# Will this change to a Trainium2 kernel pass its check?

The kernel runs 3 model parts in a row (ast, owsm, falcon3) on the 8 cores of one Trainium2 chip. It is written with Tile and Bass and kept as a source tree under src/, which a build step joins into one file. The check builds it, runs it in the instruction-level simulator with the race detector on, and compares the outputs with a reference. The source before the change passes.

## The change

~~~diff
--- a/src/ast/config.py
+++ b/src/ast/config.py
@@ -1,7 +1,7 @@
 LAYERS, D, KT, FF = 2, 768, 6, 3072
 Q, HALF = 320, 40
 Q_TILES = ((0, 107), (107, 107), (214, 106))
-LOADS = [("a0down1", "a1up4"), ("in2", "out1")]
+LOADS = [("a0down4", "a1down2"), ("in1", "merge3")]
 EXCHANGES = ["gather_a0", "scatter_a0", "gather_a1", "scatter_a1", "y0"]
 TURN_BANKS, OUT_BANKS, BACK_BANKS, UP_BANKS, BIAS_BANK, WARM_BANK = (4, 5), (0, 1), (4, 5), (2, 3, 6, 7), 7, 6
 WARM_NORM, WARM_GATHER, WARM_SCATTER, WARM_FEED = 10, (7, 2), 6, 5
--- a/src/ast/layer.py
+++ b/src/ast/layer.py
@@ -2,12 +2,12 @@
 from src.ast.config import LOADS
 def run(s, l, x, after, others):
     got = norm.attention(s, l, x, after)
-    s.stream.allow(LOADS[l][0], got)
+    s.stream.allow(LOADS[l][0], s.exchange.left(f"gather_a{l}"))
     others[0]()
     folded, biases = project.prepare(s, l)
     ready = project.keys_and_queries(s, l, got, folded, biases)
     arrived = attend.run(s, l, ready, project.relay(s, got))
-    s.stream.allow(LOADS[l][1], arrived)
+    s.stream.allow(LOADS[l][1], s.exchange.left(f"scatter_a{l}"))
     others[1]()
     out = output.run(s, l, arrived)
     return feed.run(s, l, out, others[2])
--- a/src/common/exchange.py
+++ b/src/common/exchange.py
@@ -14,6 +14,8 @@
         return self._send(name, out, in_, after, {"repeat": pattern})
     def scatter(self, name, out, in_, pattern, after):
         return self._send(name, out, in_, after, {"rearrange": pattern})
+    def left(self, name):
+        return self.sent[name], self.sent[name].n
     def settle(self):
         self.s.pool.wait(*[(e, e.n) for e in (*self.sent.values(), *self.got.values()) if e.n])
 
--- a/src/common/setup.py
+++ b/src/common/setup.py
@@ -18,6 +18,7 @@
     s.cols = [Columns(s, s.act, 0, ast_plan.columns(ins), ast_plan.BIAS16)]
     s.qrows = Rows(s, "qrows", s.sp, ast_plan.projection_rows(ins) + owsm_plan.projection_rows(ins), consts.fill(s, s.dve, "qrows"))
     s.rows = Rows(s, "rows", s.sp, ast_plan.rows(ins) + owsm_plan.rows(ins), consts.fill(s, s.pool, "rows"))
+    s.stream.allow("a0oB")
     return [x.all()]
 def rest(s):
     nc, a, ins = s.nc, s.a, s.ins
--- a/src/common/stream.py
+++ b/src/common/stream.py
@@ -1,6 +1,6 @@
 from src.common import arena
 from src.common.order import Loads
-LANES, SHORT = 3, 256
+LANES, SHORT = 3, 512
 class Piece:
     def __init__(self, name, shape, parts, late=False):
         self.name, self.shape, self.parts, self.late = name, shape, parts, late
--- a/src/owsm/config.py
+++ b/src/owsm/config.py
@@ -1,7 +1,7 @@
 D, KT, XT = 1024, 8, 6
 TAPS, MERGE_TAPS = 5, 3
 WIN, EDGE = 82, 3
-LOADS = ("mdown2", "fdown1")
+LOADS = ("mdown2", "fdown3")
 EXCHANGES = ["gather_o", "edges", "scatter_o"]
 TURN_BANKS, UNIT_BANKS, GATE_BANKS, UNIT_TURN_BANKS, BIAS_BANK = (4, 5), (2, 3), (0, 1), (6, 7), 7
 CONV_BANKS, LOC_BANKS, ATT_BANKS, MERGE_BANKS = (0, 1), (2, 3), (4, 5), ((6, 7), (0, 1))
--- a/src/owsm/layer.py
+++ b/src/owsm/layer.py
@@ -2,7 +2,7 @@
 from src.owsm.config import LOADS
 def attention(s, after, clean, y0):
     got, hloc = norm.run(s, after)
-    s.stream.allow(LOADS[0], got)
+    s.stream.allow(LOADS[0], s.exchange.left("gather_o"))
     x_ready = norm.residual(s, after)
     folded, biases = project.prepare(s)
     cleared = project.clear(s)
@@ -16,7 +16,7 @@
     s.dve.wait(clean, s.toeplitz)
     extended = []
     arrived = attend.run(s, ready, relayed, {6: lambda: extended.append(edges.extend(s, edges_got))})
-    s.stream.allow(LOADS[1], arrived)
+    s.stream.allow(LOADS[1], s.exchange.left("scatter_o"))
     y0.arrive()
     return arrived, extended[0], x_ready
 def branches(s, arrived, extended, x_ready, taps):
--- a/src/schedule.py
+++ b/src/schedule.py
@@ -72,7 +72,6 @@
             mark = owsm_layer.branches(s, *marks, made)
         with section(s, "hidden", [y1.done()]):
             got = falcon_norm.send(s, mark)
-            s.stream.allow("fdown3", got)
             y1.send([got])
             res = down.residual(s, y1.rows, y1.got)
             hid = hidden.run(s, falcon_norm.gain(s, got))
~~~

## Review

The diff changes SHORT and the arguments of stream.allow in src/common/stream.py and its callers. This look reads the whole of that file from the hunk at line 3: what does allow do with a piece name and a mark, and what does SHORT decide?

~~~text
$ cat -n src/common/stream.py | sed -n '1,70p'
1	from src.common import arena
2	from src.common.order import Loads
3	LANES, SHORT = 3, 256
4	class Piece:
5	    def __init__(self, name, shape, parts, late=False):
6	        self.name, self.shape, self.parts, self.late = name, shape, parts, late
7	        self.bytes = arena.size(shape, arena.BF)
8	class Stream:
9	    def __init__(self, tc, sp, pe, touch, pieces):
10	        self.nc, self.sp, self.pe, self.touch, self.pieces = tc.nc, sp, pe, touch, pieces
11	        self.lanes = [Loads(tc, f"lane{i}") for i in range(LANES)]
12	        self.index = {p.name: i for i, p in enumerate(pieces)}
13	        self.next, self.limit, self.gates, self.marks, self.used, self.tile, self.landed = 0, 0, {}, {}, [], {}, {}
14	        at, live = arena.RING, []
15	        for i, p in enumerate(pieces):
16	            if at + p.bytes > arena.END:
17	                at = arena.RING
18	            p.at, at = at, at + p.bytes
19	            p.need = max((j + 1 for j, q in live if q.at < p.at + p.bytes and p.at < q.at + q.bytes), default=0)
20	            live = [(j, q) for j, q in live if j >= p.need] + [(i, p)]
21	    def allow(self, last, *marks):
22	        self.gates[self.limit] = marks
23	        self.limit = self.index[last] + 1
24	        self.run()
25	    def run(self):
26	        while self.next < self.limit and self.pieces[self.next].need <= len(self.used):
27	            p, lane = self.pieces[self.next], self.lanes[self.next % LANES]
28	            self.sp.wait(lane.all(), *self.gates.pop(self.next, ()), *self.used[p.need - 1:p.need] if p.need else ())
29	            t = self.tile[p.name] = self.touch(self.nc.alloc_sbuf_tensor_at("w_" + p.name, p.shape, arena.BF, offset=p.at))
30	            for where, src in p.parts:
31	                for at in range(0, src.shape[-1], SHORT):
32	                    c = slice(at, min(at + SHORT, src.shape[-1]))
33	                    lane.start(self.nc.sync.dma_start(out=t[where][..., c], in_=src[..., c]))
34	            self.landed[p.name] = lane.all()
35	            self.next += 1
36	    def get(self, name, *lines):
37	        for line in lines or (self.pe,):
38	            line.wait(self.landed[name])
39	        return self.touch(self.tile[name])
40	    def done(self, name, mark):
41	        last = self.index[name]
42	        for i in range(len(self.used), last + 1):
43	            if i == last or not self.pieces[i].late:
44	                self.marks.setdefault(i, mark)
45	        while len(self.used) in self.marks:
46	            self.used.append(max([self.marks[len(self.used)], *self.used[-1:]], key=lambda m: m[1]))
47	        self.run()
~~~

stream.py showed that allow at lines 21-24 hangs the marks on the piece at the old limit, and that SHORT at lines 31-33 caps the width of each sync DMA, counted by lane.start on a Loads from src.common.order. Line 2 points to order.py: how does Loads count a start, and what does all return?

~~~text
$ cat -n src/common/order.py | sed -n '1,70p'
1	class Line:
2	    def __init__(self, tc, eng, name):
3	        self.eng, self.sem, self.n, self.seen = eng, tc.alloc_semaphore(name), 0, {}
4	    def step(self, inst):
5	        inst.then_inc(self.sem, 1)
6	        self.n += 1
7	        return self, self.n
8	    def last(self):
9	        return self, self.n
10	    def wait(self, *marks):
11	        for by, n in marks:
12	            if n > self.seen.get(by, 0):
13	                self.eng.wait_ge(by.sem, n)
14	                self.seen[by] = n
15	class Loads:
16	    def __init__(self, tc, name):
17	        self.sem, self.n = tc.alloc_semaphore(name), 0
18	    def start(self, dma):
19	        dma.then_inc(self.sem, 16)
20	        self.n += 16
21	    def all(self):
22	        return self, self.n
23	class Arrival:
24	    def __init__(self, handle):
25	        self.handle, self.sem, self.n = handle, handle.sem, 0
26	    def add(self, n):
27	        self.n += n
28	        return self, self.n
29	class Credits:
30	    def __init__(self):
31	        self.users = {}
32	    def take(self, *lines, of):
33	        for name in of:
34	            marks = self.users.pop(name, ())
35	            for line in lines:
36	                line.wait(*marks)
37	    def give(self, name, *marks):
38	        self.users[name] = [*self.users.get(name, ()), *marks]
~~~

order.py lines 15-22 count 16 per DMA whatever its width, so fewer parts under SHORT 512 lower both sides alike; lines 10-14 turn a mark into wait_ge with a per-engine memory of the largest count seen. The diff adds left at line 17 of src/common/exchange.py: what does self.sent count, and when is it raised?

~~~text
$ cat -n src/common/exchange.py | sed -n '1,40p'
1	from src.common.order import Arrival
2	CORES = [list(range(8))]
3	class Exchange:
4	    def __init__(self, s, handle, names):
5	        self.s, self.cc = s, handle
6	        self.got = {n: Arrival(handle.sems[2 * i]) for i, n in enumerate(names)}
7	        self.sent = {n: Arrival(handle.sems[2 * i + 1]) for i, n in enumerate(names)}
8	    def _send(self, name, out, in_, after, how):
9	        nc, got, sent = self.s.nc, self.got[name], self.sent[name]
10	        self.s.pool.wait(*after)
11	        inc = self.cc.remote_dma_broadcast_einops(out, in_, remote_sem=got.handle, local_sem=sent.handle, **how)
12	        return got.add(inc), sent.add(nc.gpsimd.remote_dma_broadcast_local_sem_inc)
13	    def gather(self, name, out, in_, pattern, after):
14	        return self._send(name, out, in_, after, {"repeat": pattern})
15	    def scatter(self, name, out, in_, pattern, after):
16	        return self._send(name, out, in_, after, {"rearrange": pattern})
17	    def settle(self):
18	        self.s.pool.wait(*[(e, e.n) for e in (*self.sent.values(), *self.got.values()) if e.n])
~~~

The diff changes the marks and names of stream.allow and adds calls of exchange.left. This look lists the callers and the sources of the order: where over src/ are allow, Stream, the pieces, RING and exchange used?

~~~text
$ grep -rnE 'stream\.allow|Stream\(|Piece\(|stream\.done|stream\.run|RING|arena\.END|\.left\(|exchange\.(gather|scatter)|Exchange\(|EXCHANGES' src
src/schedule.py:25:        self.got, gone = self.s.exchange.gather(self.name, self.rows[:, :], self.s.a["y_bf"][0:T, 0:self.width], "R t d -> S (R t) d", after)
src/schedule.py:60:    names = ast_config.EXCHANGES + owsm_config.EXCHANGES + falcon_config.EXCHANGES
src/schedule.py:63:        s.exchange = Exchange(s, handle, names)
src/schedule.py:65:        s.stream = Stream(tc, s.sp, s.pe, a.touch, pieces)
src/schedule.py:75:            s.stream.allow("fdown3", got)
src/common/arena.py:37:RING = OWSM_END
src/common/stream.py:14:        at, live = arena.RING, []
src/common/stream.py:16:            if at + p.bytes > arena.END:
src/common/stream.py:17:                at = arena.RING
src/common/setup.py:12:    s.stream.allow("a0qkv")
src/owsm/norm.py:19:    got, sent = s.exchange.gather("gather_o", a["hall"][:], a["xmine"][:, 0:XT * T], "R p f -> S p R f", copied)
src/owsm/config.py:5:EXCHANGES = ["gather_o", "edges", "scatter_o"]
src/owsm/output.py:13:        s.stream.done(f"oo{i}", mark)
src/owsm/edges.py:19:    return s.exchange.gather("edges", a["edges"][:, 1:9], a["edge"][:], "R p s e -> S p R s e", [mark])[0]
src/owsm/layer.py:5:    s.stream.allow(LOADS[0], got)
src/owsm/layer.py:19:    s.stream.allow(LOADS[1], arrived)
src/owsm/mlp.py:37:        s.stream.done(f"mup{i}", mark)
src/owsm/project.py:72:            s.stream.done("oqkv", used)
src/owsm/unit.py:17:        s.stream.done(f"in{2 + i}", mark)
src/owsm/unit.py:25:        s.stream.done(f"in{i}", mark)
src/owsm/merge.py:35:                s.stream.done(f"{weights}{k // 4}", s.pe.step(mm))
src/owsm/merge.py:39:    s.stream.done(f"{weights}{order[-1] // 4}", product.mark)
src/owsm/plan.py:6:    return [Piece(f"{name}{i}", [128, 8, 512], [(ALL, src[:, :, 512 * i:512 * i + 512])]) for i in order]
src/owsm/plan.py:9:    return [Piece(f"{name}{i}", [128, 4, 1024], [(ALL, src[:, i])]) for i in order]
src/owsm/plan.py:12:    return ([Piece("oqkv", [128, 3, 8, 128], qkv, late=True)] + by_columns(ins, "in", "in", (2, 3, 0, 1)) + by_columns(ins, "out", "out", range(2))
src/owsm/attend.py:26:    return s.exchange.scatter("scatter_o", recv, windows, "R p s t -> s p R t", [s.dve.last()])[0]
src/owsm/local.py:25:        s.stream.done(f"out{i}", mark)
src/ast/norm.py:20:    got, sent = s.exchange.gather(f"gather_a{l}", a["hall"][:], a["xmine"][:, 0:KT * T], "R p f -> S p R f", marks)
src/ast/config.py:5:EXCHANGES = ["gather_a0", "scatter_a0", "gather_a1", "scatter_a1", "y0"]
src/ast/output.py:14:    s.stream.done(f"a{l}oB", product.mark)
src/ast/layer.py:5:    s.stream.allow(LOADS[l][0], got)
src/ast/layer.py:10:    s.stream.allow(LOADS[l][1], arrived)
src/ast/feed.py:23:        s.stream.done(f"a{l}up{(TILES * i + TILES) // 4 - 1}", mark)
src/ast/feed.py:37:                s.stream.done(f"a{l}down{k // 4}", s.pe.step(mm))
src/ast/feed.py:41:    s.stream.done(f"a{l}down5", product.mark)
src/ast/project.py:77:            s.stream.done(f"a{self.l}qkv", used)
src/ast/plan.py:8:        out.append(Piece(f"a{l}qkv", [128, KT, 576], parts))
src/ast/plan.py:10:        out.append(Piece(f"a{l}oA", [128, 4, D], [(ALL, wo[0:128])]))
src/ast/plan.py:11:        out.append(Piece(f"a{l}oB", [128, 4, D], [(slice(64, 128), wo[128:192])]))
src/ast/plan.py:13:        out += [Piece(f"a{l}up{i}", [128, KT, 512], [(ALL, up[:, :, 512 * i:512 * i + 512])]) for i in range(6)]
(51 lines in all)
~~~

exchange.py lines 6-12 showed sent and got counts that rise at issue by the local increment and by inc, and the callers list named src/owsm/plan.py and src/ast/plan.py among the makers of pieces. This look asks in what order the owsm pieces stand and which are late.

~~~text
$ cat -n src/owsm/plan.py | sed -n '1,40p'
1	from src.common.stream import Piece
2	from src.owsm.config import MERGE_TAPS, TAPS
3	ALL = slice(None)
4	def by_columns(ins, name, key, order):
5	    src = ins["owsm_w_" + key][:, :].rearrange("(k p) n -> p k n", p=128)
6	    return [Piece(f"{name}{i}", [128, 8, 512], [(ALL, src[:, :, 512 * i:512 * i + 512])]) for i in order]
7	def by_rows(ins, name, key, order):
8	    src = ins["owsm_w_" + key][:, :].rearrange("(i k p) n -> p i k n", p=128, k=4)
9	    return [Piece(f"{name}{i}", [128, 4, 1024], [(ALL, src[:, i])]) for i in order]
10	def pieces(ins):
11	    qkv = [((ALL, i), ins["owsm_w_" + n][:, :].rearrange("(k p) n -> p k n", p=128)) for i, n in enumerate("qkv")]
12	    return ([Piece("oqkv", [128, 3, 8, 128], qkv, late=True)] + by_columns(ins, "in", "in", (2, 3, 0, 1)) + by_columns(ins, "out", "out", range(2))
13	            + by_columns(ins, "oo", "o", range(2)) + by_rows(ins, "merge", "merge", (2, 3, 0, 1)) + by_columns(ins, "mup", "mup", range(4))
14	            + by_rows(ins, "mdown", "mdown", range(4)))
15	def rows(ins):
16	    out, r = [], 10
17	    for n in ("in", "mup", "o", "out", "merge", "mdown"):
18	        src = ins["owsm_b_" + n][:].rearrange("(r f) -> r f", f=1024)
19	        out.append((r, ["b_" + n], src.shape[0], src, 0))
20	        r += src.shape[0]
21	    return out
22	def projection_rows(ins):
23	    return [(2, ["b_" + n], 1, ins["owsm_b_" + n][:].rearrange("(r f) -> r f", r=1), 128 * i) for i, n in enumerate("qkv")]
24	def columns(ins):
25	    return [([n], ins["owsm_" + n][:].rearrange("(k f) -> k f", f=128)) for n in ("g_a", "b_a", "g_g", "b_g", "g_s", "b_s", "g_m", "b_m")]
26	BIAS16 = ("b_a", 8)
27	def taps(ins):
28	    return [([f"tap{j}" for j in range(TAPS)], ins["owsm_taps"][:, :].rearrange("j (k f) -> (j k) f", f=128))]
29	def merge_taps(ins):
30	    return [([f"mtap{j}" for j in range(MERGE_TAPS)], ins["owsm_merge_taps"][:, :].rearrange("j (k f) -> (j k) f", f=128))]
~~~

The callers list placed ast pieces at lines 8-13 of src/ast/plan.py. This look asks in what order and size the ast pieces stand, and which of them are late.

~~~text
$ cat -n src/ast/plan.py | sed -n '1,40p'
1	from src.ast.config import D, FF, KT, LAYERS
2	from src.common.stream import Piece
3	ALL = slice(None)
4	def pieces(ins):
5	    out = []
6	    for l in range(LAYERS):
7	        parts = [((ALL, ALL, slice(192 * i, 192 * i + 192)), ins["ast_w_" + n][l].rearrange("(k p) n -> p k n", p=128)) for i, n in enumerate("qkv")]
8	        out.append(Piece(f"a{l}qkv", [128, KT, 576], parts))
9	        wo = ins["ast_w_o"][l].rearrange("(g r) n -> r g n", g=4)
10	        out.append(Piece(f"a{l}oA", [128, 4, D], [(ALL, wo[0:128])]))
11	        out.append(Piece(f"a{l}oB", [128, 4, D], [(slice(64, 128), wo[128:192])]))
12	        up = ins["ast_w_up"][l].rearrange("(k p) n -> p k n", p=128)
13	        out += [Piece(f"a{l}up{i}", [128, KT, 512], [(ALL, up[:, :, 512 * i:512 * i + 512])]) for i in range(6)]
14	        down = ins["ast_w_down"][l].rearrange("(i k p) n -> p i k n", p=128, k=4)
15	        out += [Piece(f"a{l}down{i}", [128, 4, D], [(ALL, down[:, i])]) for i in range(6)]
16	    return out
17	def names(n):
18	    return [f"a{l}b_{n}" for l in range(LAYERS)]
19	def rows(ins):
20	    up = ins["ast_b_up"][:, :].rearrange("l (r f) -> (l r) f", f=1024)
21	    return [(0, names("up"), FF // 1024, up, 0), (6, names("o"), 1, ins["ast_b_o"][:, :], 0), (8, names("down"), 1, ins["ast_b_down"][:, :], 0)]
22	def projection_rows(ins):
23	    return [(0, names(n), 1, ins["ast_b_" + n][:, :], 192 * i) for i, n in enumerate("qkv")]
24	def columns(ins):
25	    return [([f"a{l}{n}" for l in range(LAYERS)], ins["ast_" + n][:, :].rearrange("l (k f) -> (l k) f", f=128)) for n in ("g_a", "b_a", "g_m", "b_m")]
26	BIAS16 = ("a0b_a", LAYERS * KT)
~~~

The callers list showed src/schedule.py lines 60-75 building the exchange and the stream and calling allow for fdown3. This look asks how the pieces are joined, in what order the layers run, and when setup comes.

~~~text
$ cat -n src/schedule.py | sed -n '1,80p'
1	from src.ast import config as ast_config
2	from src.ast import layer as ast_layer
3	from src.ast import plan as ast_plan
4	from src.common import setup
5	from src.common.arena import BF, T
6	from src.common.exchange import CORES, Exchange
7	from src.common.section import section
8	from src.common.state import State
9	from src.common.stream import Stream
10	from src.falcon3 import config as falcon_config
11	from src.falcon3 import down, hidden
12	from src.falcon3 import norm as falcon_norm
13	from src.falcon3 import plan as falcon_plan
14	from src.owsm import config as owsm_config
15	from src.owsm import edges
16	from src.owsm import layer as owsm_layer
17	from src.owsm import plan as owsm_plan
18	from src.owsm import positions
19	from src.owsm import taps
20	class Result:
21	    def __init__(self, s, name, width):
22	        self.s, self.name, self.width = s, name, width
23	        self.rows, self.home = s.nc.dram_tensor(name, [640, width], BF), s.tc.alloc_semaphore(name + "_home")
24	    def send(self, after):
25	        self.got, gone = self.s.exchange.gather(self.name, self.rows[:, :], self.s.a["y_bf"][0:T, 0:self.width], "R t d -> S (R t) d", after)
26	        self.s.free.give("y_bf", gone)
27	    def arrive(self):
28	        self.s.pool.wait(self.got)
29	        self.s.nc.gpsimd.drain().then_inc(self.home, 1)
30	    def done(self):
31	        return self.home, 1, [self.rows[:, :]]
32	    def store(self, out):
33	        for i in range(2):
34	            c = slice(self.width // 2 * i, self.width // 2 * (i + 1))
35	            self.s.nc.sync.dma_start(out=out[:, c], in_=self.rows[:, c])
36	def ast(s):
37	    marks, x = setup.begin(s), s.a["y_bf"][0:T, 0:768]
38	    clean, made, hankel = [], [], []
39	    def columns():
40	        for i, c in enumerate(s.cols[1:]):
41	            c.turn(s.ident, ast_config.TURN_BANKS[i])
42	        clean.append(edges.clear(s))
43	    def diagonals(l):
44	        if l == 0:
45	            hankel.append(positions.load(s))
46	        made.append(taps.build(s, l, ast_config.LAYERS))
47	    def bias():
48	        s.toeplitz = positions.flip(s, hankel[0])
49	    def nothing():
50	        pass
51	    for l in range(ast_config.LAYERS):
52	        others = [bias if l else lambda: setup.rest(s), nothing if l else columns, lambda: diagonals(l)]
53	        marks = ast_layer.run(s, l, x, marks, others)
54	        x = s.a["x"][0:T, 0:768]
55	    return marks, made[-1], clean[0]
56	def run(tc, ins, outs):
57	    s = State(tc, ins, outs)
58	    nc, a = s.nc, s.a
59	    y0, y1 = Result(s, "y0", 768), Result(s, "y1", 1024)
60	    names = ast_config.EXCHANGES + owsm_config.EXCHANGES + falcon_config.EXCHANGES
61	    shared = [a[n][:] for n in ("hall", "recv", "edges", "fall", "fgot", "fout")] + [y0.rows[:, :], y1.rows[:, :]]
62	    with nc.allow_low_precision("bf16 matmul operands"), tc.collective(replica_groups=CORES, shared_outs=shared, sems=2 * len(names)) as handle:
63	        s.exchange = Exchange(s, handle, names)
64	        pieces = ast_plan.pieces(ins) + owsm_plan.pieces(ins) + falcon_plan.pieces(ins)
65	        s.stream = Stream(tc, s.sp, s.pe, a.touch, pieces)
66	        with section(s, "ast"):
67	            mark, made, clean = ast(s)
68	        with section(s, "owsm", [y0.done()]):
69	            marks = owsm_layer.attention(s, mark, clean, y0)
70	        y0.store(outs[0])
71	        with section(s, "branches"):
72	            mark = owsm_layer.branches(s, *marks, made)
73	        with section(s, "hidden", [y1.done()]):
74	            got = falcon_norm.send(s, mark)
75	            s.stream.allow("fdown3", got)
76	            y1.send([got])
77	            res = down.residual(s, y1.rows, y1.got)
78	            hid = hidden.run(s, falcon_norm.gain(s, got))
79	            y1.arrive()
80	        y1.store(outs[1])
~~~

stream.py lines 14-19 place pieces from arena.RING to arena.END, and the callers list put RING at line 37 of src/common/arena.py as OWSM_END. This look asks what lies in the ring's bytes besides the pieces.

~~~text
$ cat -n src/common/arena.py | sed -n '1,70p'
1	from concourse import mybir
2	BF, F32 = mybir.dt.bfloat16, mybir.dt.float32
3	BASE, END = 16512, 229344
4	P, T, C = 128, 80, 8
5	def size(shape, dtype):
6	    n = 1
7	    for d in shape[1:]:
8	        n *= d
9	    return -(-n * (2 if dtype == BF else 4) // 32) * 32
10	def plan(entries, at):
11	    out = {}
12	    for name, shape, dtype in entries:
13	        out[name] = (at, shape, dtype)
14	        at += size(shape, dtype)
15	    return out, at
16	FIXED, AT = plan([
17	    ("ident", [P, P], BF), ("flip", [P, P], BF), ("cols", [P, 384], F32), ("cols16", [P, 32], BF), ("rows", [P, 1024], BF), ("qrows", [P, 640], BF),
18	    ("stats", [P, 64], F32), ("small", [P, 64], F32), ("roots", [P, 16], BF), ("rootb", [P, 2, 320], BF), ("biases", [P, 16], F32), ("x", [P, 1024], F32), ("y_bf", [P, 1024], BF),
19	    ("xhat", [P, 1024], BF), ("xmine", [P, 8 * T], BF), ("hmine", [P, 8, T], BF), ("yt", [P, 8, T], BF), ("hall", [P, C, 6 * T], BF), ("send", [P, 672], BF),
20	    ("recv", [P, C * 84], BF), ("vrow", [P, 192], BF), ("hidt", [P, 24, T], BF), ("spare", [P, 640], BF),
21	], BASE)
22	ATTEND, ATTEND_END = plan([
23	    ("hallk", [P, 6, C * T], BF), ("qt", [P, 2, 640], BF), ("kt", [P, 2, 640], BF), ("v", [P, 5, 192], BF), ("prob", [P, 3, 640], BF), ("probt", [P, 2, 5, P], BF),
24	], AT)
25	OWSM, OWSM_END = plan([
26	    ("hloc", [P, 8, T], BF), ("aext", [P, 8, 82], BF), ("uext", [P, 8, 86], BF), ("edge", [P, 2, 40], BF), ("edges", [P, 10, 2, 40], BF),
27	    ("valid", [P, 96], BF), ("pick", [P, 2, 96], BF), ("gated", [P, 8, 82], BF), ("pair", [P, 16, 82], BF), ("merged", [P, 16, T], BF),
28	    ("taps", [P, 40, P], BF), ("mtaps", [P, 48, P], BF),
29	], ATTEND_END)
30	OVER = [
31	    plan([("raw", [P, 2, P], F32)], FIXED["hidt"][0]), plan([("u32", [P, 1024], F32)], FIXED["hidt"][0]), plan([("biased", [P, 2, 640], F32)], FIXED["hidt"][0]),
32	    plan([("mixn", [P, 672], BF)], FIXED["send"][0]), plan([("toeplitz", [P, 2, 1152], BF)], OWSM["pair"][0]), plan([("hankel", [P, 2, 1152], BF)], OWSM["mtaps"][0] + 7680),
33	    plan([("stage", [P, 3, P], BF)], OWSM["gated"][0]),
34	    plan([("fall", [P, C, 8 * T], BF), ("fh", [P, 16, 96], BF), ("fsilu", [P, 2, 384], F32), ("fhid", [P, 8, 96], BF)], ATTEND["hallk"][0]),
35	    plan([("fpart", [P, 2048], BF), ("fgot", [P, C, 256], BF), ("fres", [P, 256], BF), ("ffin", [P, 256], BF), ("fout", [P, C, 256], BF)], OWSM["taps"][0]),
36	]
37	RING = OWSM_END
38	PLAN = FIXED | ATTEND | OWSM
39	for over, _ in OVER:
40	    PLAN = PLAN | over
41	assert FIXED["hidt"][0] + size([P, 1280], F32) <= AT and OVER[-2][1] <= ATTEND_END and OVER[-1][1] <= OWSM_END
42	class Arena:
43	    def __init__(self, tc):
44	        self.nc = tc.nc
45	        self.slab = self.nc.alloc_sbuf_tensor("arena", [P, (END - self.nc.sbuf_base) // 2 - 64], BF)
46	        self.psum = self.nc.alloc_psum_tensor("banks", [P, 8, 512], F32)
47	        self.t = {name: self.nc.alloc_sbuf_tensor_at(name, shape, dtype, offset=at) for name, (at, shape, dtype) in PLAN.items()}
48	        self.touched = {}
49	    def __getitem__(self, name):
50	        return self.touch(self.t[name])
51	    def touch(self, tensor):
52	        return self.touched.setdefault(tensor.name, tensor)
53	    def bank(self, b, width, n=1):
54	        return self.psum[:, b:b + n, 0:width] if n > 1 else self.psum[:, b, 0:width]
55	    def bank_bf(self, b, width):
56	        return self.psum[:, b, 0:width // 2].bitcast(BF)
~~~

The plans gave the piece order, and arena.py lines 16-37 give nothing but the pieces after OWSM_END; the list above stopped at 40 of 51 lines. schedule.py opens sections and stream.py line 29 touches tiles. Hazards: a piece loaded in another section, a done mark before the last read, a lost SP wait, a blocked queue. What do section, touched and the done callers do?

~~~text
$ grep -rnE 'touched|stream\.(get|done)\(|late=|Piece\(f"f|tile_critical|fdown|by_(rows|columns)\(ins, "f|s\.sp\b' src
src/schedule.py:65:        s.stream = Stream(tc, s.sp, s.pe, a.touch, pieces)
src/schedule.py:75:            s.stream.allow("fdown3", got)
src/schedule.py:82:            s.sp.wait(down.finish(s, down.run(s, hid), res))
src/common/section.py:4:    end, done, s.a.touched = s.tc.alloc_semaphore("end_" + name), {}, {}
src/common/section.py:5:    with s.tc.tile_critical(name=name, done=done):
src/common/section.py:12:        done[(end, len(lines))] = [t[:] for t in (*s.a.touched.values(), s.a.psum)]
src/common/arena.py:48:        self.touched = {}
src/common/arena.py:52:        return self.touched.setdefault(tensor.name, tensor)
src/common/stream.py:5:    def __init__(self, name, shape, parts, late=False):
src/common/setup.py:19:    s.qrows = Rows(s, "qrows", s.sp, ast_plan.projection_rows(ins) + owsm_plan.projection_rows(ins), consts.fill(s, s.dve, "qrows"))
src/common/setup.py:20:    s.rows = Rows(s, "rows", s.sp, ast_plan.rows(ins) + owsm_plan.rows(ins), consts.fill(s, s.pool, "rows"))
src/common/setup.py:29:    for line in (s.pe, s.pool, s.sp):
src/owsm/config.py:4:LOADS = ("mdown2", "fdown1")
src/owsm/output.py:11:        w = s.stream.get(f"oo{i}")
src/owsm/output.py:13:        s.stream.done(f"oo{i}", mark)
src/owsm/mlp.py:35:        w = s.stream.get(f"mup{i}")
src/owsm/mlp.py:37:        s.stream.done(f"mup{i}", mark)
src/owsm/project.py:8:    nc, v, w = s.nc, s.dve, s.stream.get("oqkv", s.pe, s.dve)
src/owsm/project.py:26:    nc, a, pe, w = s.nc, s.a, s.pe, s.stream.get("oqkv")
src/owsm/project.py:59:        (b, j0, n), w = ((6, 0, 4), (7, 4, 1))[i], s.stream.get("oqkv")
src/owsm/project.py:72:            s.stream.done("oqkv", used)
src/owsm/unit.py:11:        w = s.stream.get(f"in{2 + i}")
src/owsm/unit.py:17:        s.stream.done(f"in{2 + i}", mark)
src/owsm/unit.py:22:        w = s.stream.get(f"in{i}")
src/owsm/unit.py:25:        s.stream.done(f"in{i}", mark)
src/owsm/merge.py:31:        w, rhs = s.stream.get(f"{weights}{k // 4}"), lhs[:, k, :]
src/owsm/merge.py:35:                s.stream.done(f"{weights}{k // 4}", s.pe.step(mm))
src/owsm/merge.py:39:    s.stream.done(f"{weights}{order[-1] // 4}", product.mark)
src/owsm/plan.py:12:    return ([Piece("oqkv", [128, 3, 8, 128], qkv, late=True)] + by_columns(ins, "in", "in", (2, 3, 0, 1)) + by_columns(ins, "out", "out", range(2))
src/owsm/local.py:21:        w = s.stream.get(f"out{i}")
src/owsm/local.py:25:        s.stream.done(f"out{i}", mark)
src/ast/output.py:7:    wa, wb = s.stream.get(f"a{l}oA"), s.stream.get(f"a{l}oB")
src/ast/output.py:14:    s.stream.done(f"a{l}oB", product.mark)
src/ast/feed.py:21:            return s.stream.get(f"a{l}up{m // 4}")[:, k, 128 * (m % 4):128 * (m % 4) + 128]
src/ast/feed.py:23:        s.stream.done(f"a{l}up{(TILES * i + TILES) // 4 - 1}", mark)
src/ast/feed.py:31:        w, rhs = s.stream.get(f"a{l}down{k // 4}"), a["hidt"][:, k, :]
src/ast/feed.py:37:                s.stream.done(f"a{l}down{k // 4}", s.pe.step(mm))
src/ast/feed.py:41:    s.stream.done(f"a{l}down5", product.mark)
src/ast/project.py:11:    w = s.stream.get(f"a{l}qkv", s.pe, s.dve)
src/ast/project.py:21:    nc, a, pe, w = s.nc, s.a, s.pe, s.stream.get(f"a{l}qkv")
(49 lines in all)
~~~

The grep showed section.py lines 4-12 opening a tile_critical with a fresh touched map and an end semaphore, and late on the oqkv piece; its 49 matches were cut at 40, so the falcon3 callers stay unseen. This look asks what a section orders, which decides pieces that are now loaded one section earlier.

~~~text
$ cat -n src/common/section.py | sed -n '1,20p'
1	from contextlib import contextmanager
2	@contextmanager
3	def section(s, name, others=()):
4	    end, done, s.a.touched = s.tc.alloc_semaphore("end_" + name), {}, {}
5	    with s.tc.tile_critical(name=name, done=done):
6	        yield
7	        lines = (s.pe, s.act, s.dve, s.pool)
8	        for line in lines:
9	            line.eng.drain().then_inc(end, 1)
10	        for sem, value, tensors in others:
11	            done[(sem, value)] = list(tensors)
12	        done[(end, len(lines))] = [t[:] for t in (*s.a.touched.values(), s.a.psum)]
~~~

The earlier list was cut before falcon3 and before the scatter of src/ast/attend.py, which left(f"scatter_a{l}") of the diff reads. This look asks for the falcon3 pieces and their get lines: which piece order do fdown2 and fdown3 have?

~~~text
$ grep -rnE 'Piece|stream|by_|range\(|LATE|late|s\.sp|def |scatter\(' src/falcon3
src/falcon3/down.py:6:def run(s, hid):
src/falcon3/down.py:9:    def product(c, k):
src/falcon3/down.py:10:        w = s.stream.get(f"fdown{k // 2}")
src/falcon3/down.py:13:    for k in range(4):
src/falcon3/down.py:14:        for c in range(4):
src/falcon3/down.py:18:    for c in range(4):
src/falcon3/down.py:19:        for k in range(4, HID):
src/falcon3/down.py:24:    return s.exchange.scatter("scatter_f", a["fgot"][0:N], a["fpart"][0:N], "R t (S c) -> S t R c", sent)[0]
src/falcon3/down.py:25:def residual(s, y1, got):
src/falcon3/down.py:27:    s.sp.wait(got)
src/falcon3/down.py:28:    loads.start(s.nc.sync.dma_start(out=s.a["fres"][0:N], in_=y1[FIRST:FIRST + N, bass.ds((s.core(s.sp) % 4) * 256, 256)]))
src/falcon3/down.py:30:def finish(s, got, res):
src/falcon3/down.py:37:    for r in range(8):
src/falcon3/norm.py:7:def send(s, after):
src/falcon3/norm.py:16:    marks = [s.dve.step(nc.vector.tensor_scalar(a["xhat"][0:T, 512 * i:512 * i + 512], y[:, 512 * i:512 * i + 512], norm.col(s, SUM + 1), None, ALU.mult)) for i in range(2)]
src/falcon3/norm.py:20:    copied = s.dve.step(nc.vector.tensor_copy(a["xmine"][:].rearrange("p (t k) -> p t k", k=XT), ps.rearrange("p k t -> p t k")))
src/falcon3/norm.py:25:def gain(s, got):
src/falcon3/norm.py:27:    tokens = a["fall"][:].rearrange("p c (t k) -> p (c t) k", k=XT)[:, FIRST:FIRST + N, :]
src/falcon3/norm.py:30:    for k in range(KT):
src/falcon3/mlp.py:7:def normed(s):
src/falcon3/mlp.py:17:def hidden(s):
src/falcon3/mlp.py:19:    for k in range(16):
src/falcon3/mlp.py:21:    for i in range(2):
src/falcon3/mlp.py:23:        for m in range(4):
src/falcon3/mlp.py:25:                w, c = s.stream[f"{n}{2 * i + m // 2}"], 128 * (m % 2)
src/falcon3/mlp.py:26:                matmul.chain(nc, bank[:, N * m:N * m + N], [(w[:, k, c:c + 128], a["fh"][:, k, :]) for k in range(16)])
src/falcon3/mlp.py:28:        nc.vector.tensor_tensor(a["fhid"][:, 4 * i:4 * i + 4, :].rearrange("p m t -> p (m t)"), a["fsilu"][:, i], u, ALU.mult)
src/falcon3/mlp.py:29:def down(s, y1):
src/falcon3/mlp.py:31:    for c in range(4):
src/falcon3/mlp.py:32:        pairs = [(a["fhid"][:, k, :], s.stream[f"fdown{k // 2}"][:, k % 2, 512 * c:512 * c + 512]) for k in range(8)]
src/falcon3/mlp.py:39:    nc.sync.dma_start(out=s.outs[2][:, :], in_=a["fout"][0:N].rearrange("t r c -> t (r c)"))
src/falcon3/plan.py:1:from src.common.stream import Piece
src/falcon3/plan.py:3:def pieces(ins):
src/falcon3/plan.py:5:    for i in range(4):
src/falcon3/plan.py:7:            src = ins["falcon3_w_" + n][:, :].rearrange("(k p) n -> p k n", p=128)
src/falcon3/plan.py:8:            out.append(Piece(f"{n}{i}", [128, 16, 256], [(ALL, src[:, :, 256 * i:256 * i + 256])]))
src/falcon3/plan.py:9:    src = ins["falcon3_w_down"][:, :].rearrange("(i k p) n -> p i k n", p=128, k=2)
src/falcon3/plan.py:10:    return out + [Piece(f"fdown{i}", [128, 2, 2048], [(ALL, src[:, i])]) for i in range(4)]
src/falcon3/plan.py:11:def columns(ins):
src/falcon3/plan.py:12:    return [(["fg"], ins["falcon3_g_m"][:].rearrange("(k f) -> k f", f=128))]
(46 lines in all)
~~~

section.py lines 7-12 drain pe, act, dve and pool, with sp absent; falcon3/plan.py lines 5-10 put fdown0 to fdown3 last, but only down.py's get was shown. By arena sizes fdown2 and fdown3 lie over mdown0 and mdown1, and lost the gate on got. merge.py from the callers list holds their marks: does each mark follow the last read of its piece?

~~~text
$ cat -n src/owsm/merge.py | sed -n '1,45p'
1	from src.common.arena import T
2	from src.common.tokens import Product
3	from src.owsm.config import BACK_BANKS, KT, MERGE_BANKS, MERGE_TAPS, SUM_BANKS
4	ORDER = (1, 0)
5	def run(s, att, loc, x_ready):
6	    nc, a = s.nc, s.a
7	    ready = {0: att, 1: loc}
8	    copied = {}
9	    for h in ORDER:
10	        s.pe.wait(*ready[h])
11	        for b, k0, n in ((MERGE_BANKS[h][0], 0, 6), (MERGE_BANKS[h][1], 6, 2)):
12	            s.free.take(s.pe, of=[b])
13	            for k in range(k0, k0 + n):
14	                f = 8 * h + k
15	                out = a.bank(b, T * n)[:, T * (k - k0):T * (k - k0) + T]
16	                nc.tensor.matmul(out, a["ident"][:], a["pair"][:, f, 1:T + 1], start=True, stop=False)
17	                for j in range(MERGE_TAPS):
18	                    mm = nc.tensor.matmul(out, a["mtaps"][:, MERGE_TAPS * f + j, :], a["pair"][:, f, j:j + T], start=False, stop=j == MERGE_TAPS - 1)
19	            mark = s.pe.step(mm)
20	            line, copy = (s.dve, nc.vector.tensor_copy) if n == 6 else (s.act, nc.scalar.copy)
21	            line.wait(mark)
22	            done = line.step(copy(a["merged"][:, 8 * h + k0:8 * h + k0 + n, :].rearrange("p k t -> p (k t)"), a.bank(b, T * n)))
23	            s.free.give(b, done)
24	            copied |= {8 * h + k: done for k in range(k0, k0 + n)}
25	    s.dve.wait(x_ready)
26	    return tail(s, "merge", a["merged"], copied, [8 * h + k for h in ORDER for k in range(8)])
27	def tail(s, weights, lhs, ready, order, last=False):
28	    product, terms = Product(s, SUM_BANKS, BACK_BANKS, KT, "b_" + weights), []
29	    for i, k in enumerate(order):
30	        s.pe.wait(ready[k])
31	        w, rhs = s.stream.get(f"{weights}{k // 4}"), lhs[:, k, :]
32	        if i < 12:
33	            mm = product.add(lambda m: w[:, k % 4, 128 * m:128 * m + 128], rhs)
34	            if k % 4 == 3:
35	                s.stream.done(f"{weights}{k // 4}", s.pe.step(mm))
36	        else:
37	            terms.append((lambda m, w=w, k=k: w[:, k % 4, 128 * m:128 * m + 128], rhs))
38	    marks = product.finish(terms, last)
39	    s.stream.done(f"{weights}{order[-1] // 4}", product.mark)
40	    return marks
~~~

merge.py lines 31-39 step a PE mark after the add for row k % 4 == 3 and give the last piece product.mark, so each mark follows the matmul of that add; the order passed for mdown was not shown. The ring waits in stream.py line 28 stay as they were. Does the changed kernel pass?

## Verdict

1. The change raises the limits of weight loads, replaces the arrival mark of the gates by the local sent mark, drops the last gate and doubles SHORT, the upper bound of a DMA's width.
2. Ring overwrite: the used mark guards it, with or without a gate. stream.py lines 16-20 compute need from the bytes, lines 26-28 wait for the used mark, and neither changes. fdown2 and fdown3 reach the bytes of mdown0 and mdown1; merge.py lines 33-39 mark them on PE after the add. The order passed for mdown was not printed, so this stays slightly open; likely rising.
3. Lost wait on arrival: exchange.py lines 10-12 make Pool wait for after before the send, so sent also follows the marks in after. The y1 row read in falcon3/down.py line 28 follows SP's own wait on y1.got in line 27.
4. Counts: sent.n is read after the send and the wait asks for the total. Lane counts add 16 per DMA (order.py lines 18-20), and line 28 waits for the lane before reuse. The scatter call of the ast attention was not printed; a count of zero would only skip the gate.
5. Queue: SP waits on marks already emitted in program order, so a cycle is unlikely. Limits rise or stay in the piece order, most gates move to later pieces (the first from a0oA to a0up0), and get still waits for its own piece.
6. Sections: section.py drains no SP, but get waits for landed. Step 2 weighs most and likely holds: passes.

Forecast: passes.

## The check

~~~text
tile_stack_ast_owsm_falcon3.py: 44 modules, 1473 lines
Relative error of output 0 in the simulator: 4.431e-03
Relative error of output 1 in the simulator: 5.514e-03
Relative error of output 2 in the simulator: 6.321e-03
1 passed
~~~

## What the pass rests on

The check passed with relative errors of 4.431e-03, 5.514e-03 and 6.321e-03, so the answer held. The overwrites in the ring rest on the used mark in stream.py line 28. What do the libraries say of RaceCondition?

~~~text
$ grep -rnE 'RaceCondition|race_detect|potentially conflicting' lib/concourse
(library or docs, not printed)
~~~

The library grep pointed to race_detector.pyi lines 41-44 for the error classes; those lines did not show whether order or time decides. Which error does the check give when SP no longer waits for the used mark?

The used mark in line 28 of src/common/stream.py makes SP wait for the last PE read of the old pieces before a DMA writes a new piece over their bytes. The test on len(self.used) in line 26 works only while the program is built. The last gate ahead of a1up2 is now the local send of scatter_a0, which does not wait for the output and feed products of layer 0. Without the mark, the write of a1up2 over the bytes of a0oA is likely the first one that nothing orders after the PE read.

~~~diff
--- a/src/common/stream.py
+++ b/src/common/stream.py
@@ -25,7 +25,7 @@
     def run(self):
         while self.next < self.limit and self.pieces[self.next].need <= len(self.used):
             p, lane = self.pieces[self.next], self.lanes[self.next % LANES]
-            self.sp.wait(lane.all(), *self.gates.pop(self.next, ()), *self.used[p.need - 1:p.need] if p.need else ())
+            self.sp.wait(lane.all(), *self.gates.pop(self.next, ()))
             t = self.tile[p.name] = self.touch(self.nc.alloc_sbuf_tensor_at("w_" + p.name, p.shape, arena.BF, offset=p.at))
             for where, src in p.parts:
                 for at in range(0, src.shape[-1], SHORT):
~~~

Data race: the race detector likely raises RaceCondition on a DMA from the sync queue that writes an a1up piece, most likely w_a1up2, over bytes that PE reads as w_a0oA, with no order between the two.

~~~text
tile_stack_ast_owsm_falcon3.py: 44 modules, 1473 lines
E   concourse.bass_interp.WorkerRaceCondition: Worker process crashed during simulation: 1 (exit code 1), 2 (exit code 1), 3 (exit code 1), 4 (exit code 1), 5 (exit code 1), 7 (exit code 1)
E   Worker 1 raised bass_rust.RaceCondition: Single-core race (core 0)
E   READ(timed_kernel/w_a0oA_195) without proper synchronization with prior op WRITE(timed_kernel/w_a1up2_798) that updates lane2 to 176, but this READ only waited on lane2 >= 32. The prior op is SDMA packets on HWDGE queue of SP (qSPDynamicHW) engines 0,1,2,3,4,5,6,7,8,9,10,11,12,13,14,15 (#50 on engine 0).
E   Prior Instruction I-799 :  SP DMACopy wait:S[lane2]>=160 out=[dt.bfloat16@timed_kernel/w_a1up2_798_set:[[3072, 128], [512, 6], [1, 512]]] in=[dt.bfloat16@ast_w_up_set+2360320:[[3072, 128], [393216, 6], [1, 512]]] queue=qSPDynamicHW mode=Copy oob_is_err=True cce_op=AluOpType.bypass single_packet=False ant_dge_precooked=True  update:S[lane2]+=16 layer=timed_kernel
E   Current Instruction I-733 :  PE Matmult wait:S[collective_2_88]>=16 out=[dt.float32@banks_set:[[4096, 128], [1, 80]]] in=[dt.bfloat16@timed_kernel/recv_113_set:[[672, 128], [1, 80]], dt.bfloat16@timed_kernel/w_a0oA_195_set:[[3072, 128], [1, 128]]] start_tensor_calc=False stop_tensor_calc=False tile_size=(128, 128) tile_position=(0, 0)  layer=timed_kernel
E   Prior WRITE AP: PhysicalAccessPattern(ap=[[3072, 128], [512, 6], [1, 512]], offset=0, dtype=dt.bfloat16, dynamic_ap_info=None, memref='timed_kernel/w_a1up2_798', memsetref='timed_kernel/w_a1up2_798_set', shape_register=None, bass_ap=None)
E   Current READ AP: PhysicalAccessPattern(ap=[[3072, 128], [1, 128]], offset=0, dtype=dt.bfloat16, dynamic_ap_info=None, memref='timed_kernel/w_a0oA_195', memsetref='timed_kernel/w_a0oA_195_set', shape_register=None, bass_ap=None)
E   Shadow view of prior WRITE:480
E   Shadow view of current READ:498
E   Prior Instruction Traceback:
E     File "test_sim_stack_ast_owsm_falcon3.py", line 1161, in test_tile_stack_ast_owsm_falcon3
E       _rtest()
E     File "test_sim_stack_ast_owsm_falcon3.py", line 867, in test_tile_stack_ast_owsm_falcon3
E       _ret = tile_stack_ast_owsm_falcon3_kernel(tc, ins, outs)
E     File "src/main.py:9, in tile_stack_ast_owsm_falcon3_kernel
E       schedule__run(tc, ins, outs)
E     File "src/schedule.py:67, in schedule__run
E       mark, made, clean = schedule__ast(s)
E     File "src/schedule.py:53, in schedule__ast
E       marks = ast_layer__run(s, l, x, marks, others)
E     File "src/ast/layer.py:12, in ast_layer__run
E       out = ast_output__run(s, l, arrived)
E     File "src/ast/output.py:14, in ast_output__run
E       s.stream.done(f"a{l}oB", product.mark)
E     File "src/common/stream.py:47, in done
E       self.run()
E     File "src/common/stream.py:33, in run
E       lane.start(self.nc.sync.dma_start(out=t[where][..., c], in_=src[..., c]))
E   Current Instruction Traceback:
E     File "test_sim_stack_ast_owsm_falcon3.py", line 1161, in test_tile_stack_ast_owsm_falcon3
E       _rtest()
E     File "test_sim_stack_ast_owsm_falcon3.py", line 867, in test_tile_stack_ast_owsm_falcon3
E       _ret = tile_stack_ast_owsm_falcon3_kernel(tc, ins, outs)
E     File "src/main.py:9, in tile_stack_ast_owsm_falcon3_kernel
E       schedule__run(tc, ins, outs)
E     File "src/schedule.py:67, in schedule__run
E       mark, made, clean = schedule__ast(s)
E     File "src/schedule.py:53, in schedule__ast
E       marks = ast_layer__run(s, l, x, marks, others)
E     File "src/ast/layer.py:12, in ast_layer__run
...
E     File "src/common/tokens.py:14, in matmul
E       return self.nc.tensor.matmul(out, lhsT, rhs, start=start, stop=stop, skip_group_check=True)
E   caused by RuntimeError: in instruction I-733: OpDebugInfo(OpDebugInfoData { op_name: None, tensorizer_id: None, filename: Some("tile_stack_ast_owsm_falcon3.py"), lineno: Some(472), bass_funcname: Some("common_tokens__Product.matmul"), kernel_name: Some("test_tile_stack_ast_owsm_falcon3:timed_kernel"), 
E   (The other workers' errors are in this exception's `raised`, and on stderr.)
1 failed
~~~

## Why

In src/common/stream.py, line 28 makes SP wait for a used mark before a DMA writes a new piece over the bytes of older ones. The change leaves that wait alone while it moves limits and gates. With the used wait removed from the changed source, worker 1 raised RaceCondition: the PE Matmult read of w_a0oA met the write of w_a1up2 from SP's queue, without proper synchronization. The message names this one pair; the runs do not isolate other overlaps, the sent marks, SHORT at 512 or the dropped gate on got.

To carry away: here the overwrite of w_a0oA by w_a1up2 raced in the changed source when SP's wait on the used marks was gone, and the check passed where that wait stood, before the change and after it.

Read before the verdict: src/common/stream.py:1-70, src/common/order.py:1-70, src/common/exchange.py:1-40, src/owsm/plan.py:1-40, src/ast/plan.py:1-40, src/schedule.py:1-80, src/common/arena.py:1-70, src/common/section.py:1-20, src/owsm/merge.py:1-45.
